# Will this change to a Trainium2 kernel pass its check?

The kernel runs 3 model parts in a row (fnetb, mingru, cerebras) on the 8 cores of one Trainium2 chip. It is written with Tile and Bass and kept as a source tree under src/, which a build step joins into one file. The check builds it, runs it in the instruction-level simulator with the race detector on, and compares the outputs with a reference. The source before the change passes.

## The change

~~~diff
--- a/src/cerebras/finish.py
+++ b/src/cerebras/finish.py
@@ -13,7 +13,7 @@
     for r in range(8):
         ins = c.PE.matmul(out, lhsT=mem["ident"][:], rhs=mem["parts"][:, r, :], start=False, stop=r == 7)
     wait(c.DVE, c.pe, c.pe.by(ins))
-    v = c.dve.by(c.DVE.tensor_tensor(mem["y_own"][:], out, mem["x_own"][:, 0:192], op=A.add))
+    v = c.dve.by(c.DVE.tensor_tensor(mem["y_own"][:], out, mem["x_own"][:], op=A.add))
     wait(c.POOL, c.dve, v)
     c.links.to_root(2, lambda r: mem["all_y"][:, r, :], mem["y_own"][:])
     c.holds(c.pe, *c.names("parts", "ident", "ones", "end_bias"), c.bank[4])
--- a/src/cerebras/intake.py
+++ b/src/cerebras/intake.py
@@ -1,4 +1,3 @@
-from concourse import bass
 from src.common import norm
 from src.common.flip import gained
 from src.common.tick import wait
@@ -6,12 +5,10 @@
 def normalize(core, arrived):
     c, x = core, core.mem["row_in"]
     pieces = [x[:, 0:384], x[:, 384:768]]
-    v = norm.stats(c, pieces, EPS, True, [(c.pool, arrived)] * 2)
+    v = norm.stats(c, pieces, EPS, True, [(c.pool, arrived)] * 2, of="_in")
     wait(c.ACT, c.pool, arrived)
-    counts = norm.scale(c, pieces, True, v)
-    offset = (c.DVE.partition_id() % 4) * 192
-    c.dve.by(c.DVE.tensor_copy(c.mem["x_slice"][:], x[:, bass.ds(offset, 192)]))
-    c.holds(c.dve, x, c.mem["x_slice"])
+    counts = norm.scale(c, pieces, True, v, of="_in")
+    c.holds(c.dve, x)
     c.holds(c.act, x)
     return counts
 def flip(core, counts):
@@ -22,7 +19,7 @@
     for h in (0, 1):
         for i in range(3):
             at = 128 * (3 * h + i)
-            ins = c.PE.matmul(c.bank[h][:, 64 * i : 64 * i + 64], lhsT=mem["rows"][:, at : at + 128], rhs=mem["pick"][:], start=True, stop=True)
+            ins = c.PE.matmul(c.bank[h][:, 64 * i : 64 * i + 64], lhsT=mem["rows_in"][:, at : at + 128], rhs=mem["ident"][0:64, 0:64], start=True, stop=True)
         flipped.append(c.pe.by(ins))
     for h, eng, tick in ((0, c.DVE, c.dve), (1, c.ACT, c.act)):
         wait(eng, c.pe, flipped[h])
@@ -31,6 +28,6 @@
                 ins = gained(c, h, mem["h_t"][:, j, :], c.bank[h][:, 64 * i : 64 * i + 64], c.columns.col(GAIN, j), c.columns.col(BIAS, j))
         tick.by(ins)
         c.holds(tick, mem["h_t"], c.bank[h], mem["cols"])
-    c.holds(c.pe, *c.names("rows", "pick"), c.bank[0], c.bank[1])
+    c.holds(c.pe, *c.names("rows_in", "ident"), c.bank[0], c.bank[1])
     return [c.dve.now, c.act.now]
 
--- a/src/cerebras/out.py
+++ b/src/cerebras/out.py
@@ -1,7 +1,9 @@
+from src.common.arena import F32
 from src.common.tick import wait
 def project(core):
     c, mem, out = core, core.mem, core.bank[0][:, 0:192]
     w = c.stream.use("co")
+    wait(c.PE, c.pool, c.sliced)
     c.PE.matmul(out, lhsT=mem["ident"][:], rhs=mem["x_slice"][:], start=True, stop=False)
     c.PE.matmul(out, lhsT=mem["ones"][:], rhs=mem["o_bias"][:], start=False, stop=False)
     wait(c.PE, *c.links.mix.now)
@@ -14,13 +16,14 @@
     c.holds(c.pe, *c.names("ident", "x_slice", "ones", "o_bias", "all_mix"), c.bank[0])
     return v
 def exchange(core, summed):
-    c, mem, x = core, core.mem, core.mem["x_own"]
+    c, mem, x = core, core.mem, core.mem["x_sent"]
     out = c.bank[0][:, 0:192]
     wait(c.DVE, c.pe, summed)
     c.DVE.tensor_copy(x[:, 0:192], out)
-    v = c.dve.by(c.DVE.bn_stats(x[:, 192:198], out))
+    v = c.dve.by(c.DVE.bn_stats(x[:, 192:204].bitcast(F32), out))
+    c.dve.by(c.DVE.tensor_copy(mem["x_own"][:], out))
     wait(c.POOL, c.dve, v)
     c.links.gather(c.links.x, mem["all_x"][:], x[:])
-    c.holds(c.dve, x, c.bank[0])
+    c.holds(c.dve, x, mem["x_own"], c.bank[0])
     c.holds(c.pool, x, mem["all_x"])
 
--- a/src/cerebras/plan.py
+++ b/src/cerebras/plan.py
@@ -1,14 +1,15 @@
 from src.common.arena import BF, F32
 TENSORS = {
     "v_bias": ("const", 5440, (1, 384), BF), "o_bias": ("const", 6208, (1, 192), BF), "ones32": ("const", 6592, (128, 1), F32),
-    "pick": ("const", 6624, (128, 64), BF), "parity": ("const", 6752, (128, 192), BF),
+    "parity": ("const", 6624, (128, 192), BF),
     "flipped_keys": ("keys", 0, (128, 192, 128), BF), "values": ("values", 0, (128, 96, 256), BF),
-    "row_in": ("act", 16896, (128, 768), BF), "all_mix": ("act", 25728, (128, 8, 192), BF), "parts": ("act", 25728, (128, 8, 192), BF),
-    "all_x": ("act", 6144, (128, 8, 198), F32), "h_t": ("act", 3072, (128, 12, 64), BF), "q_t": ("act", 4608, (128, 192), BF),
-    "k_t": ("act", 4992, (128, 192), BF), "qk": ("act", 5376, (128, 192), F32), "new_v": ("act", 23040, (64, 384), BF),
-    "spread": ("act", 23808, (64, 3, 64), BF), "scores": ("act", 0, (128, 192), F32), "weights": ("act", 768, (64, 384), F32),
-    "twice": ("act", 24192, (64, 3, 2, 128), BF), "weights_t": ("act", 37728, (128, 2, 192), BF), "mix_t": ("act", 38496, (128, 192), BF),
-    "x_own": ("act", 28800, (128, 198), F32), "end_bias": ("act", 30368, (1, 192), BF),
+    "row_in": ("act", 16896, (64, 768), BF), "rows_in": ("act", 23040, (64, 768), BF), "stat_in": ("act", 39584, (64, 8), F32),
+    "raw_in": ("act", 39616, (64, 12), F32), "all_mix": ("act", 25728, (128, 8, 192), BF), "parts": ("act", 25728, (128, 8, 192), BF),
+    "all_x": ("act", 6144, (128, 8, 204), BF), "x_sent": ("act", 29600, (128, 204), BF), "h_t": ("act", 3072, (128, 12, 64), BF), "q_t": ("act", 4608, (128, 192), BF),
+    "k_t": ("act", 4992, (128, 192), BF), "qk": ("act", 5376, (128, 192), F32), "new_v": ("act", 24576, (64, 384), BF),
+    "spread": ("act", 25344, (64, 3, 64), BF), "scores": ("act", 0, (128, 192), F32), "weights": ("act", 768, (64, 384), F32),
+    "twice": ("act", 23040, (64, 3, 2, 128), BF), "weights_t": ("act", 37728, (128, 2, 192), BF), "mix_t": ("act", 38496, (128, 192), BF),
+    "x_own": ("act", 28800, (128, 192), F32), "end_bias": ("act", 30368, (1, 192), BF),
     "x_slice": ("act", 30752, (128, 192), BF), "peak": ("act", 31136, (64, 16), F32), "y_own": ("act", 31200, (128, 192), BF),
     "wide_rows": ("act", 31584, (128, 1536), BF), "h2_t": ("act", 0, (128, 12, 128), BF), "hidden3": ("act", 3072, (128, 6, 128), BF),
     "partial": ("act", 34656, (128, 1536), BF), "all_y": ("act", 0, (128, 8, 192), BF),
--- a/src/cerebras/prepare.py
+++ b/src/cerebras/prepare.py
@@ -1,17 +1,14 @@
-from concourse import bass
 from src.common import consts
 from src.common.tick import wait
 def load(core):
     consts.put(core, core.late, core.ACT, [("v_bias", consts.row(core, "cerebras_b_v")), ("o_bias", consts.row(core, "cerebras_b_o"))])
 def build(core):
     c, V, mem = core, core.DVE, core.mem
-    half = V.partition_id() % 2
     V.memset(mem["ones32"][:], 1.0)
-    c.dve.by(V.tensor_copy(mem["pick"][:], mem["ident"][:, bass.ds(half * 64, 64)]))
     v = c.dve.by(V.memset(mem["parity"][:], 0.0))
     wait(V, c.dve, v)
     on = mem["parity"][:].rearrange("p (q f) -> p q f", f=2)
     V.memset(on[0:64, :, 0], 1.0)
     c.dve.by(V.memset(on[64:128, :, 1], 1.0))
-    c.holds(c.dve, *c.names("ones32", "pick", "parity", "ident"))
+    c.holds(c.dve, *c.names("ones32", "parity"))
 
--- a/src/cerebras/widen.py
+++ b/src/cerebras/widen.py
@@ -1,4 +1,5 @@
 from src.common import norm
+from src.common.arena import F32
 from src.common.flip import gained
 from src.common.tick import wait
 from src.cerebras.config import EPS, MLP_BIAS, MLP_GAIN
@@ -6,7 +7,7 @@
     c, mem, x, rows = core, core.mem, core.mem["all_x"], core.mem["wide_rows"]
     for eng in (c.DVE, c.ACT):
         wait(eng, *c.links.x.now)
-    v = norm.aggregate(c, x[:, :, 192:198], EPS, True)
+    v = norm.aggregate(c, x[:, :, 192:204].bitcast(F32), EPS, True)
     wait(c.ACT, c.dve, v)
     wait(c.DVE, c.dve, v)
     ready = [None] * 4
--- a/src/common/core.py
+++ b/src/common/core.py
@@ -10,7 +10,7 @@
         self.PE, self.ACT, self.DVE, self.POOL, self.SP = nc.tensor, nc.scalar, nc.vector, nc.gpsimd, nc.sync
         self.pe, self.act, self.dve, self.pool = (Tick(tc, n) for n in ("pe", "act", "dve", "pool"))
         self.first, self.small, self.late = (Tick(tc, n) for n in ("first", "small", "late"))
-        self.cached = [Tick(tc, f"cached{i}") for i in range(4)]
+        self.cached = [Tick(tc, f"cached{i}") for i in range(6)]
         self.table = [Tick(tc, f"table{i}") for i in range(5)]
         self.mem = Arena(nc)
         self.bank = self.mem.banks
--- a/src/common/exchange.py
+++ b/src/common/exchange.py
@@ -13,7 +13,8 @@
         self.core = core
         self.sent, self.lent, self.cast, self.read = (tick(n) for n in ("sent", "lent", "cast", "read"))
         self.pair, self.shared = ([tick(f"{n}{e}") for e in range(4)] for n in ("pair", "shared"))
-        self.ends, self.rows, self.mix, self.x, self.parts = (tick(n) for n in ("ends_in", "rows_in", "mix_in", "x_in", "parts_in"))
+        self.ends, self.mix, self.x, self.parts = (tick(n) for n in ("ends_in", "mix_in", "x_in", "parts_in"))
+        self.rows, self.slices = tick("rows_in"), tick("slices_in")
         self.hello = tick("hello")
         self.root = [tick(f"root{i}") for i in range(3)]
         self.reads = dict.fromkeys(range(8), 0)
@@ -51,10 +52,10 @@
         to = route(arm, rank)
         self.core.POOL.remote_dma(theirs, mine, arrived.sem, self.read.sem, **to)
         return engines(to)
-    def fan_out(self, theirs, mine):
-        G = self.core.POOL
-        send = lambda arm, rank: sum(self.transfer(arm, r, self.rows, theirs, mine) for r in (7, 6, 5, 4, 3, 2, 1, 0)) if rank == 0 else 0
-        return self.arms(send, lambda rank: G.wait_ge(self.rows.sem, 16 if rank < 4 else 8))
+    def fan_out(self, arrived, theirs, mine):
+        G, transfer = self.core.POOL, self.transfer
+        send = lambda arm, rank: sum(transfer(arm, r, arrived, theirs, mine(r)) for r in range(8)) if rank == 0 else 0
+        return self.arms(send, lambda rank: G.wait_ge(arrived.sem, 16 if rank < 4 else 8))
     def to_root(self, i, theirs, mine):
         G, arrived = self.core.POOL, self.root[i]
         send = lambda arm, rank: self.transfer(arm, 0, arrived, theirs(rank), mine)
--- a/src/common/norm.py
+++ b/src/common/norm.py
@@ -5,8 +5,8 @@
 IDENTITY = mybir.ActivationFunctionType.Identity
 def halves(core):
     return [core.bank[h][:, 0:384] for h in (0, 1)]
-def stats(core, pieces, eps, centred, ready=(), keep=None):
-    c, raw = core, core.mem["raw"]
+def stats(core, pieces, eps, centred, ready=(), keep=None, of=""):
+    c, raw = core, core.mem["raw" + of]
     for i in (0, 1):
         if ready:
             wait(c.DVE, *ready[i])
@@ -21,9 +21,9 @@
         c.kept = a
     wait(c.DVE, c.dve, v)
     c.holds(c.dve, raw)
-    return aggregate(c, raw[:], eps, centred)
-def aggregate(core, raw, eps, centred):
-    c, st = core, core.mem["stat"]
+    return aggregate(c, raw[:], eps, centred, of)
+def aggregate(core, raw, eps, centred, of=""):
+    c, st = core, core.mem["stat" + of]
     v = c.dve.by(c.DVE.bn_aggr(st[:, 0:2], raw))
     wait(c.DVE, c.dve, v)
     if not centred:
@@ -35,21 +35,21 @@
         v = c.dve.by(c.DVE.tensor_scalar(st[:, 3:4], st[:, 0:1], st[:, 2:3], -1.0, op0=A.mult, op1=A.mult))
     c.holds(c.dve, st)
     return v
-def on_dve(core, out, piece, centred):
-    c, st = core, core.mem["stat"]
+def on_dve(core, out, piece, centred, of=""):
+    c, st = core, core.mem["stat" + of]
     if centred:
         return c.dve.by(c.DVE.tensor_scalar(out, piece, st[:, 0:1], st[:, 2:3], op0=A.subtract, op1=A.mult))
     return c.dve.by(c.DVE.tensor_scalar(out, piece, st[:, 2:3], None, op0=A.mult))
-def on_act(core, out, piece, centred):
-    c, st = core, core.mem["stat"]
+def on_act(core, out, piece, centred, of=""):
+    c, st = core, core.mem["stat" + of]
     return c.act.by(c.ACT.activation(out, piece, IDENTITY, bias=st[:, 3:4] if centred else 0.0, scale=st[:, 2:3]))
-def scale(core, pieces, centred, counted):
-    c, st, rows = core, core.mem["stat"], core.mem["rows"]
+def scale(core, pieces, centred, counted, of=""):
+    c, st, rows = core, core.mem["stat" + of], core.mem["rows" + of]
     wait(c.ACT, c.dve, counted)
     wait(c.DVE, c.dve, counted)
     wait(c.DVE, c.act, c.kept)
-    a = on_act(c, rows[:, 384:768], pieces[1], centred)
-    d = on_dve(c, rows[:, 0:384], pieces[0], centred)
+    a = on_act(c, rows[:, 384:768], pieces[1], centred, of)
+    d = on_dve(c, rows[:, 0:384], pieces[0], centred, of)
     c.holds(c.dve, st, rows)
     c.holds(c.act, st, rows)
     return d, a
--- a/src/common/stream.py
+++ b/src/common/stream.py
@@ -1,6 +1,6 @@
 from src.common.arena import REGION
 from src.common.tick import Tick, wait, waits
-UNIT, UNITS, SEMS, DEPTH = 1536, REGION["ring"][1] // 1536, 24, 6
+UNIT, UNITS, SEMS, DEPTH = 1536, REGION["ring"][1] // 1536, 24, 5
 class Load:
     def __init__(self, name, source, shape, units, at):
         self.name, self.source, self.shape, self.units, self.at = name, source, shape, units, at
@@ -32,7 +32,7 @@
                     return
                 self.hold()
                 waits(c.SP, c.free[row[4]])
-                tick = c.cached[len(self.flying) % 4]
+                tick = c.cached[len(self.flying) % len(c.cached)]
                 self.flying.append((tick, tick.by(c.SP.dma_start(out=row[3], in_=row[1]), 16)))
                 c.holds(tick, row[2])
             elif not self.ring_load(row):
--- a/src/mingru/carry.py
+++ b/src/mingru/carry.py
@@ -1,4 +1,5 @@
 from concourse import bass, mybir
+from src.common import ring
 from src.common.tick import wait
 A = mybir.AluOpType
 def in_order(core, tile, width):
@@ -17,22 +18,40 @@
     return v
 def exchange(core, v):
     c, mem = core, core.mem
+    bank = ring.take(c, 7)
+    wait(c.PE, c.dve, v)
+    w = c.pe.by(c.PE.transpose(bank[0:12, 0:128], mem["step"][:], mem["ident32"][:]))
+    wait(c.DVE, c.pe, w)
+    v = c.dve.by(c.DVE.tensor_copy(mem["step_t"][:], bank[0:12, 0:128]))
+    ring.done(c, 7, c.dve)
     wait(c.POOL, c.dve, v)
-    c.links.gather(c.links.ends, mem["steps"][:], mem["step"][:])
-    c.holds(c.pool, mem["step"])
-def combine(core):
-    c, V, steps, out = core, core.DVE, core.mem["steps"], core.mem["carries"]
+    c.links.gather(c.links.ends, mem["steps_t"][:], mem["step_t"][:])
+    c.holds(c.pe, *c.names("step", "ident32"), bank)
+    c.holds(c.dve, mem["step_t"])
+    c.holds(c.pool, mem["step_t"])
+def receive(core):
+    c, mem = core, core.mem
+    bank = ring.take(c, 7)
+    wait(c.PE, *c.links.ends.now)
+    for r in range(8):
+        ins = c.PE.transpose(bank[:, 12 * r : 12 * r + 12], mem["steps_t"][:, r, :], mem["ident32"][0:12, 0:12])
+    c.holds(c.pe, mem["steps_t"], mem["ident32"], bank)
+    return c.pe.by(ins)
+def combine(core, received):
+    c, V, out = core, core.DVE, core.mem["carries"]
+    steps = c.bank[7][:, 0:96].rearrange("p (r k) -> p r k", r=8)
     both = lambda g, at: steps[:, 2 * g : 2 * g + 2, at : at + 6]
     slot = lambda g: out[:, g, :].rearrange("p (h c) -> p h c", h=2)
     pid = V.partition_id()
     V.memset(out[:, 0, :], 0.0)
-    wait(V, *c.links.ends.now)
+    wait(V, c.pe, received)
     v = c.dve.by(V.tensor_copy(slot(1), both(0, 6)))
     for g in (1, 2):
         wait(V, c.dve, v)
         v = c.dve.by(V.tensor_tensor(slot(g + 1), slot(g), both(g, 0), op=A.mult))
         wait(V, c.dve, v)
         v = c.dve.by(V.tensor_tensor(slot(g + 1), slot(g + 1), both(g, 6), op=A.add))
+    ring.done(c, 7, c.dve)
     wait(V, c.dve, v)
     entering = out[:].rearrange("p g c -> p (g c)")[:, bass.ds(pid * 6, 6)]
     first, second = in_order(c, c.mem["carry"], 6)
@@ -41,6 +60,6 @@
     v = c.dve.by(V.tensor_tensor(second, entering, ends[:, 0:6], op=A.mult))
     wait(V, c.dve, v)
     v = c.dve.by(V.tensor_tensor(second, second, ends[:, 6:12], op=A.add))
-    c.holds(c.dve, steps, out, *c.names("carry", "last"))
+    c.holds(c.dve, out, *c.names("carry", "last"))
     return v
 
--- a/src/mingru/gates.py
+++ b/src/mingru/gates.py
@@ -7,7 +7,7 @@
 A, SIGMOID = mybir.AluOpType, mybir.ActivationFunctionType.Sigmoid
 def weight(core, name, f):
     return lambda k: core.stream.by_name[f"{name}{k // 2}"].tensor[:, k % 2, 128 * f : 128 * f + 128]
-def forget_and_feed(core, xt):
+def forget_and_feed(core, xt, between):
     c, mem = core, core.mem
     for k in range(3):
         c.stream.use(f"gf{k}")
@@ -28,6 +28,7 @@
         fed = c.dve.by(c.DVE.scalar_tensor_tensor(feed, bank[:, 256:512], c.columns.col(U_BIAS, f), drop, op0=A.add, op1=A.mult))
         ring.done(c, i, c.dve)
         scanned.append(scan.local(c, f, decay, feed, fed))
+        between(f)
     c.stream.free(*(f"g{n}{k}" for n in "fu" for k in range(3)))
     c.holds(c.pe, xt, *c.bank[5:8])
     c.holds(c.act, *c.names("decay", "drop", "forget_bias"), *c.bank[5:8])
--- a/src/mingru/plan.py
+++ b/src/mingru/plan.py
@@ -5,8 +5,8 @@
     "decay": ("values", LATER + 12288, (128, 2, 256), F32), "drop": ("values", LATER + 14336, (128, 2, 256), F32),
     "feed": ("values", LATER + 16384, (128, 2, 256), F32), "side": ("values", LATER + 18432, (128, 6, 256), BF),
     "trail": ("values", LATER + 21504, (128, 2, 256), BF), "last": ("values", LATER + 22528, (128, 2, 12), F32),
-    "step": ("values", LATER + 22624, (128, 12), F32), "steps": ("values", LATER + 22688, (128, 8, 12), F32),
-    "carries": ("values", LATER + 23072, (128, 4, 12), F32), "carry": ("values", LATER + 23264, (128, 2, 6), F32), "opened": ("act", 3072, (128, 2, 512), BF),
+    "step": ("values", LATER + 22624, (128, 12), F32), "carries": ("values", LATER + 23072, (128, 4, 12), F32),
+    "carry": ("values", LATER + 23264, (128, 2, 6), F32), "step_t": ("act", 23040, (12, 128), F32), "steps_t": ("act", 23552, (12, 8, 128), F32), "opened": ("act", 3072, (128, 2, 512), BF),
     "forget_bias": ("const", 5376, (128, 12), F32), "out_bias": ("const", 3840, (1, 768), BF),
 }
 def pairs(ins, name):
--- a/src/plan.py
+++ b/src/plan.py
@@ -13,9 +13,9 @@
     ins, values = core.ins, core.mem["values"]
     keys = lambda first, last: cerebras.keys(ins, first, last)
     early, later = (lambda a, b: cerebras.values(ins, values, a, b, "values, first half")), (lambda a, b: cerebras.values(ins, values, a, b, "values, second half"))
-    rows = fnetb.tables(ins) + fnetb.up(ins) + keys(0, 2) + fnetb.down(ins) + early(0, 4)
-    rows += mingru.gates(ins) + early(4, 8) + mingru.sides(ins) + keys(2, 8)
-    rows += mingru.up(ins) + keys(8, 10) + mingru.down(ins) + keys(10, 16) + later(8, 12)
-    rows += cerebras.heads(ins) + later(12, 16) + cerebras.dense(ins)
+    gates = mingru.gates(ins)
+    rows = fnetb.tables(ins) + fnetb.up(ins) + keys(0, 2) + fnetb.down(ins) + keys(2, 8) + gates[:4] + early(0, 8)
+    rows += gates[4:] + mingru.sides(ins) + mingru.up(ins) + mingru.down(ins) + keys(8, 16) + later(8, 16)
+    rows += cerebras.heads(ins) + cerebras.dense(ins)
     core.stream.list(rows)
 
--- a/src/schedule.py
+++ b/src/schedule.py
@@ -71,7 +71,7 @@
     return sums.share(c, e, xt, flip(c, xt, norm.scale(c, pieces, centred, v), gain, bias))
 def gates_part(c, gather):
     mem = c.mem
-    c.keys.flip("aaa")
+    c.keys.flip("aaaaaa")
     summed = sums.receive(c, 1)
     c.stream.pump()
     v = norm.stats(c, norm.halves(c), fnetb.EPS, True, summed)
@@ -79,7 +79,7 @@
     v = finish.mean_square(c, kept, mingru.EPS)
     pieces = [mem["keep"][:, 384 * h : 384 * h + 384] for h in (0, 1)]
     wait(c.ACT, c.dve, kept[1])
-    c.keys.flip("aaaaaa")
+    c.keys.flip("aaaaaaaaaaaa")
     scaled = norm.scale(c, pieces, False, v)
     ready = sums.share(c, 1, mem["xt1"], flip(c, mem["xt1"], scaled, mingru.GAIN))
     c.links.to_root(0, lambda r: gather[128 * r : 128 * r + 128, :], mem["keep"][:])
@@ -90,12 +90,13 @@
     waits(c.PE, ready[0])
     begun = sides.begin(c, mem["xt1"])
     waits(c.PE, ready[1])
-    carry.exchange(c, carry.join(c, gates.forget_and_feed(c, mem["xt1"])))
+    joined = carry.join(c, gates.forget_and_feed(c, mem["xt1"], lambda f: None))
     sided = sides.end(c, mem["xt1"], begun)
+    carry.exchange(c, joined)
     c.stream.pump()
+    c.keys.flip("aaaaaaaa")
+    counts = trail.trail(c, carry.combine(c, carry.receive(c)), sided)
     c.keys.flip("aaaa")
-    counts = trail.trail(c, carry.combine(c), sided)
-    c.keys.flip("aaaaa")
     c.stream.pump()
     product = lambda s: out.product(c, s, "go", 6, lambda f: (c.dve, counts[s, f]), "out_bias")
     sums.send(c, 2, product(1))
@@ -117,8 +118,10 @@
     a, d = sums.copy(c, 0, c.mem["keep"], [n for _, n in summed])
     wait(c.POOL, c.act, a)
     wait(c.POOL, c.dve, d)
-    v = c.links.fan_out(c.mem["row_in"][:], c.mem["keep"][:])
-    c.holds(c.pool, *c.names("keep", "row_in"))
+    keep = c.mem["keep"]
+    v = c.links.fan_out(c.links.rows, c.mem["row_in"][:], lambda r: keep[64 * (r % 2) : 64 * (r % 2) + 64, :])
+    c.sliced = c.links.fan_out(c.links.slices, c.mem["x_slice"][:], lambda r: keep[:, 192 * (r % 4) : 192 * (r % 4) + 192])
+    c.holds(c.pool, *c.names("keep", "row_in", "x_slice"))
     return v
 def attention(c, arrived, gather):
     mem = c.mem
@@ -142,4 +145,10 @@
     mixed = mix.cached(c, weights.columns(c, d, a))
     preload.preload(c, F.Gelu_apprx_tanh)
     mix.exchange(c, mixed)
+    first_used_later(c)
+def first_used_later(c):
+    tensors = c.names("x_sent", "x_own", "all_x", "end_bias", "wide_rows", "h2_t", "hidden3", "partial", "parts", "y_own", "all_y")
+    c.POOL.clobber_nop([c.POOL.lower_ap(t[:]) for t in tensors])
+    c.pool.by(c.POOL.nop())
+    c.holds(c.pool, *tensors)
 
~~~

## Review

The diff adds or moves many tiles by byte offset: rows_in, stat_in, raw_in, x_sent, step_t, steps_t, new_v, spread, twice and parity in src/cerebras/plan.py and src/mingru/plan.py. The question for this search over src: which tiles sit in the regions act and const, at which offsets and shapes, and which of them overlap the moved tiles?

~~~text
$ grep -rnE '"(act|const)", |REGION' src
src/common/arena.py:3:REGION = {"const": (0, 7168), "keys": (7168, 49152), "values": (56320, 49152), "ring": (105472, 67584), "act": (173056, 39744)}
src/common/arena.py:12:        start, size = REGION[region]
src/common/core.py:11:        self.pe, self.act, self.dve, self.pool = (Tick(tc, n) for n in ("pe", "act", "dve", "pool"))
src/common/stream.py:1:from src.common.arena import REGION
src/common/stream.py:3:UNIT, UNITS, SEMS, DEPTH = 1536, REGION["ring"][1] // 1536, 24, 6
src/common/shared.py:3:    "xt0": ("act", 0, (128, 2, 6, 128), BF), "xt1": ("act", 3072, (128, 2, 6, 128), BF), "hidden": ("act", 6144, (128, 12, 256), BF),
src/common/shared.py:4:    "send": ("act", 12288, (128, 768), BF), "rows": ("act", 13824, (128, 768), BF), "keep": ("act", 15360, (128, 768), BF),
src/common/shared.py:5:    **{f"recv{e}": ("act", 16896 + 1536 * e, (128, 768), BF) for e in range(4)},
src/common/shared.py:6:    "stat": ("act", 39424, (128, 8), F32), "raw": ("act", 39456, (128, 12), F32), "spare": ("act", 39520, (128, 8), F32),
src/common/shared.py:7:    "square_sums": ("act", 39552, (128, 2), F32),
src/common/consts.py:5:    "ident32": ("const", 0, (128, 128), F32), "ident": ("const", 512, (128, 128), BF), "ones": ("const", 1984, (1, 128), BF), "hello": ("const", 2240, (128, 16), BF),
src/common/columns.py:5:PLAN = {"cols": ("const", 1024, (128, 112), F32), "vecs": ("const", 1472, (112, 128), BF)}
src/fnetb/plan.py:7:    "wide": ("values", LATER + 9216, (128, 768), F32), "gain_row": ("act", 23040, (1, 768), BF), "bias_row": ("act", 24576, (1, 768), BF),
src/fnetb/plan.py:8:    "down_bias": ("const", 2304, (1, 768), BF),
src/mingru/plan.py:9:    "carries": ("values", LATER + 23072, (128, 4, 12), F32), "carry": ("values", LATER + 23264, (128, 2, 6), F32), "opened": ("act", 3072, (128, 2, 512), BF),
src/mingru/plan.py:10:    "forget_bias": ("const", 5376, (128, 12), F32), "out_bias": ("const", 3840, (1, 768), BF),
src/cerebras/plan.py:3:    "v_bias": ("const", 5440, (1, 384), BF), "o_bias": ("const", 6208, (1, 192), BF), "ones32": ("const", 6592, (128, 1), F32),
src/cerebras/plan.py:4:    "pick": ("const", 6624, (128, 64), BF), "parity": ("const", 6752, (128, 192), BF),
src/cerebras/plan.py:6:    "row_in": ("act", 16896, (128, 768), BF), "all_mix": ("act", 25728, (128, 8, 192), BF), "parts": ("act", 25728, (128, 8, 192), BF),
src/cerebras/plan.py:7:    "all_x": ("act", 6144, (128, 8, 198), F32), "h_t": ("act", 3072, (128, 12, 64), BF), "q_t": ("act", 4608, (128, 192), BF),
src/cerebras/plan.py:8:    "k_t": ("act", 4992, (128, 192), BF), "qk": ("act", 5376, (128, 192), F32), "new_v": ("act", 23040, (64, 384), BF),
src/cerebras/plan.py:9:    "spread": ("act", 23808, (64, 3, 64), BF), "scores": ("act", 0, (128, 192), F32), "weights": ("act", 768, (64, 384), F32),
src/cerebras/plan.py:10:    "twice": ("act", 24192, (64, 3, 2, 128), BF), "weights_t": ("act", 37728, (128, 2, 192), BF), "mix_t": ("act", 38496, (128, 192), BF),
src/cerebras/plan.py:11:    "x_own": ("act", 28800, (128, 198), F32), "end_bias": ("act", 30368, (1, 192), BF),
src/cerebras/plan.py:12:    "x_slice": ("act", 30752, (128, 192), BF), "peak": ("act", 31136, (64, 16), F32), "y_own": ("act", 31200, (128, 192), BF),
src/cerebras/plan.py:13:    "wide_rows": ("act", 31584, (128, 1536), BF), "h2_t": ("act", 0, (128, 12, 128), BF), "hidden3": ("act", 3072, (128, 6, 128), BF),
src/cerebras/plan.py:14:    "partial": ("act", 34656, (128, 1536), BF), "all_y": ("act", 0, (128, 8, 192), BF),
~~~

The result listed the act and const tiles: src/fnetb/plan.py line 7 puts gain_row at 23040 and bias_row at 24576, the bytes that src/cerebras/plan.py and src/mingru/plan.py now hand to rows_in, step_t and steps_t. The question for the file src/fnetb/plan.py: what else is declared there, in values, and which stream rows does it build?

~~~text
$ cat -n src/fnetb/plan.py | sed -n '1,60p'
1	from src.common.arena import BF, F32
2	LATER = 24576
3	TENSORS = {
4	    "cos_t": ("values", 0, (128, 2, 1024), BF), "sin_t": ("values", 4096, (128, 2, 1024), BF), "x_cols": ("values", 8192, (128, 8, 384), BF),
5	    "angles": ("values", 14336, (128, 8, 512), BF), "x_rows": ("values", LATER, (128, 768), BF), "mixed": ("values", LATER + 3072, (128, 3, 512), BF),
6	    "gain_rows": ("values", LATER + 6144, (128, 768), BF), "bias_rows": ("values", LATER + 7680, (128, 768), BF),
7	    "wide": ("values", LATER + 9216, (128, 768), F32), "gain_row": ("act", 23040, (1, 768), BF), "bias_row": ("act", 24576, (1, 768), BF),
8	    "down_bias": ("const", 2304, (1, 768), BF),
9	}
10	def tables(ins):
11	    return [(f"{t}_d", ins[f"fnetb_{t}_d"].rearrange("(c p) d -> p c d", p=128), (128, 3, 768), 3) for t in ("cos", "sin")]
12	def up(ins):
13	    w = ins["fnetb_w_m0up"]
14	    return [(f"fup{k}", w[128 * k : 128 * k + 128, :], (128, 1536), 2) for k in range(6)]
15	def down(ins):
16	    w = ins["fnetb_w_m0down"].rearrange("(k c p) d -> k p c d", p=128, c=2)
17	    return [(f"fdown{k}", w[k], (128, 2, 768), 2) for k in range(6)]
~~~

It showed cos_t, sin_t, x_cols and angles in the lower half of values, which moved rows also fill, and the row builders of the stream. The hunk of src/common/core.py raises the cached ticks to 6; that of src/common/stream.py cuts DEPTH to 5 and indexes the cached ticks modulo their number. The question for that file: what do DEPTH, hold and the cached row branch wait for, and can an earlier cached row block the ring rows behind it?

~~~text
$ cat -n src/common/stream.py | sed -n '1,80p'
1	from src.common.arena import REGION
2	from src.common.tick import Tick, wait, waits
3	UNIT, UNITS, SEMS, DEPTH = 1536, REGION["ring"][1] // 1536, 24, 6
4	class Load:
5	    def __init__(self, name, source, shape, units, at):
6	        self.name, self.source, self.shape, self.units, self.at = name, source, shape, units, at
7	        self.tensor, self.landed, self.ready, self.freed = None, None, 0, None
8	class Stream:
9	    def __init__(self, core):
10	        self.core, self.landed = core, [Tick(core.tc, f"load{i}") for i in range(SEMS)]
11	        self.rows, self.loads, self.by_name, self.next, self.head, self.issued = [], [], {}, 0, 0, 0
12	        self.flying = []
13	    def list(self, rows):
14	        for row in rows:
15	            if len(row) == 5:
16	                self.rows.append(row)
17	                continue
18	            name, source, shape, units = row
19	            if self.head % UNITS + units > UNITS:
20	                self.head += UNITS - self.head % UNITS
21	            load = Load(name, source, shape, units, self.head)
22	            self.head += units
23	            self.rows.append(load)
24	            self.loads.append(load)
25	            self.by_name[name] = load
26	    def pump(self, most=99):
27	        c = self.core
28	        for _ in range(min(most, len(self.rows) - self.next)):
29	            row = self.rows[self.next]
30	            if isinstance(row, tuple):
31	                if row[4] not in c.free:
32	                    return
33	                self.hold()
34	                waits(c.SP, c.free[row[4]])
35	                tick = c.cached[len(self.flying) % 4]
36	                self.flying.append((tick, tick.by(c.SP.dma_start(out=row[3], in_=row[1]), 16)))
37	                c.holds(tick, row[2])
38	            elif not self.ring_load(row):
39	                return
40	            self.next += 1
41	    def hold(self):
42	        if len(self.flying) >= DEPTH:
43	            wait(self.core.SP, *self.flying[-DEPTH])
44	    def ring_load(self, load):
45	        c, i = self.core, self.issued
46	        over = [x for x in self.loads[:i] if x.at < load.at + load.units - UNITS and x.at + x.units > load.at - UNITS]
47	        if i >= SEMS:
48	            over.append(self.loads[i - SEMS])
49	        if any(x.freed is None for x in over):
50	            return False
51	        self.hold()
52	        load.tensor = c.mem.place(load.name, "ring", load.at % UNITS * UNIT, load.shape)
53	        for x in over:
54	            wait(c.SP, c.pe, x.freed)
55	        load.landed = self.landed[i % SEMS]
56	        load.ready = load.landed.by(c.SP.dma_start(out=load.tensor[:], in_=load.source), 16)
57	        self.flying.append((load.landed, load.ready))
58	        c.holds(load.landed, load.tensor)
59	        self.issued += 1
60	        return True
61	    def use(self, name):
62	        load = self.by_name[name]
63	        assert load.tensor is not None, f"{name} has not been issued: its place is still taken"
64	        wait(self.core.PE, load.landed, load.ready)
65	        return load.tensor
66	    def free(self, *names):
67	        for name in names:
68	            load = self.by_name[name]
69	            load.freed = self.core.pe.n
70	            self.core.holds(self.core.pe, load.tensor)
~~~

Those lines showed that hold waits for the load DEPTH places back and that a cached row stops the queue until its label is in c.free. The question, across src: where are c.free, c.cached, stat, gain_row, bias_row, row_in, x_slice and pick used, so that the readers of these tiles can be found?

~~~text
$ grep -rnE '\.free\[|c\.cached|\.cached\b|"pick"|gain_row"|bias_row"|"x_slice"|"row_in"|"steps|fan_out|x_own|"stat"|"end_bias|norm\.(stats|aggregate|scale)' src
src/schedule.py:70:    v = norm.stats(c, pieces, eps, centred, ready, keep)
src/schedule.py:71:    return sums.share(c, e, xt, flip(c, xt, norm.scale(c, pieces, centred, v), gain, bias))
src/schedule.py:77:    v = norm.stats(c, norm.halves(c), fnetb.EPS, True, summed)
src/schedule.py:83:    scaled = norm.scale(c, pieces, False, v)
src/schedule.py:120:    v = c.links.fan_out(c.mem["row_in"][:], c.mem["keep"][:])
src/schedule.py:121:    c.holds(c.pool, *c.names("keep", "row_in"))
src/schedule.py:137:    scored = scores.cached(c, c.keys, q)
src/schedule.py:142:    mixed = mix.cached(c, weights.columns(c, d, a))
src/common/norm.py:26:    c, st = core, core.mem["stat"]
src/common/norm.py:39:    c, st = core, core.mem["stat"]
src/common/norm.py:44:    c, st = core, core.mem["stat"]
src/common/norm.py:47:    c, st, rows = core, core.mem["stat"], core.mem["rows"]
src/common/core.py:13:        self.cached = [Tick(tc, f"cached{i}") for i in range(4)]
src/common/core.py:20:        self.listed = [self.pe, self.act, self.dve, self.pool, self.first, self.small, self.late, *self.cached]
src/common/stream.py:34:                waits(c.SP, c.free[row[4]])
src/common/stream.py:35:                tick = c.cached[len(self.flying) % 4]
src/common/shared.py:6:    "stat": ("act", 39424, (128, 8), F32), "raw": ("act", 39456, (128, 12), F32), "spare": ("act", 39520, (128, 8), F32),
src/common/exchange.py:54:    def fan_out(self, theirs, mine):
src/fnetb/tokens.py:29:    c.free["values, first half"] = [c.pe.now]
src/fnetb/tables.py:21:    rows = (("gain_row", "fnetb_g_b0"), ("bias_row", "fnetb_b_b0"), ("down_bias", "fnetb_b_m0down"))
src/fnetb/tables.py:33:    c.holds(c.pe, *c.names("ones", "gain_row", "bias_row"), *c.bank[0:4])
src/fnetb/plan.py:7:    "wide": ("values", LATER + 9216, (128, 768), F32), "gain_row": ("act", 23040, (1, 768), BF), "bias_row": ("act", 24576, (1, 768), BF),
src/fnetb/finish.py:8:    c, st, V, counts = core, core.mem["stat"], core.DVE, []
src/fnetb/finish.py:22:    c, mem, st = core, core.mem, core.mem["stat"]
src/mingru/trail.py:17:    c.free["values, second half"] = [c.dve.now]
src/mingru/plan.py:8:    "step": ("values", LATER + 22624, (128, 12), F32), "steps": ("values", LATER + 22688, (128, 8, 12), F32),
src/mingru/carry.py:21:    c.links.gather(c.links.ends, mem["steps"][:], mem["step"][:])
src/mingru/carry.py:24:    c, V, steps, out = core, core.DVE, core.mem["steps"], core.mem["carries"]
src/cerebras/mix.py:12:    waits(c.PE, [t.now for t in c.cached])
src/cerebras/intake.py:7:    c, x = core, core.mem["row_in"]
src/cerebras/intake.py:9:    v = norm.stats(c, pieces, EPS, True, [(c.pool, arrived)] * 2)
src/cerebras/intake.py:11:    counts = norm.scale(c, pieces, True, v)
src/cerebras/intake.py:13:    c.dve.by(c.DVE.tensor_copy(c.mem["x_slice"][:], x[:, bass.ds(offset, 192)]))
src/cerebras/intake.py:14:    c.holds(c.dve, x, c.mem["x_slice"])
src/cerebras/intake.py:25:            ins = c.PE.matmul(c.bank[h][:, 64 * i : 64 * i + 64], lhsT=mem["rows"][:, at : at + 128], rhs=mem["pick"][:], start=True, stop=True)
src/cerebras/intake.py:34:    c.holds(c.pe, *c.names("rows", "pick"), c.bank[0], c.bank[1])
src/cerebras/widen.py:9:    v = norm.aggregate(c, x[:, :, 192:198], EPS, True)
src/cerebras/widen.py:18:        c.holds(tick, x, rows, mem["stat"])
src/cerebras/plan.py:4:    "pick": ("const", 6624, (128, 64), BF), "parity": ("const", 6752, (128, 192), BF),
src/cerebras/plan.py:6:    "row_in": ("act", 16896, (128, 768), BF), "all_mix": ("act", 25728, (128, 8, 192), BF), "parts": ("act", 25728, (128, 8, 192), BF),
(52 lines in all)
~~~

It showed that src/fnetb/tables.py line 33 holds gain_row and bias_row on PE, src/fnetb/tokens.py line 29 frees the first half of values, and mix.py line 12 waits for each cached tick. The question for src/common/exchange.py, from the fan_out and slices hunks: how do gather and fan_out order a remote write against the receiver's own earlier accesses, and do two fan-outs keep separate counts?

~~~text
$ cat -n src/common/exchange.py | sed -n '1,80p'
1	from concourse.libnrt import PhysicalAddress
2	from concourse.replica_groups import get_dma_mask_from_physical, logical_to_physical_core_id
3	from src.common.tick import Tick, wait
4	ARMS = 128
5	def route(arm, rank):
6	    there = PhysicalAddress.from_phys(logical_to_physical_core_id(arm.logical - arm.logical % 8 + rank))
7	    return dict(pid=there.pnc, routing_id=there.rid, dma_engine_mask=get_dma_mask_from_physical(arm.pa.phys, there.phys))
8	def engines(to):
9	    return bin(to["dma_engine_mask"]).count("1")
10	class Links:
11	    def __init__(self, core):
12	        tick = lambda name: Tick(core.tc, name, fresh=True)
13	        self.core = core
14	        self.sent, self.lent, self.cast, self.read = (tick(n) for n in ("sent", "lent", "cast", "read"))
15	        self.pair, self.shared = ([tick(f"{n}{e}") for e in range(4)] for n in ("pair", "shared"))
16	        self.ends, self.rows, self.mix, self.x, self.parts = (tick(n) for n in ("ends_in", "rows_in", "mix_in", "x_in", "parts_in"))
17	        self.hello = tick("hello")
18	        self.root = [tick(f"root{i}") for i in range(3)]
19	        self.reads = dict.fromkeys(range(8), 0)
20	    def to_pair(self, arrived, read, theirs, mine):
21	        c = self.core
22	        for arm in c.POOL.switch_core_id(n=ARMS):
23	            c.POOL.remote_dma(theirs, mine, arrived.sem, read.sem, **route(arm, arm.logical % 8 ^ 1))
24	        arrived.arrives(16)
25	        read.arrives(16)
26	        return c.pool.by(c.POOL.nop())
27	    def gather(self, arrived, theirs, mine):
28	        self.broadcast(arrived, theirs, mine, repeat="R p f -> S p R f")
29	    def scatter(self, arrived, theirs, mine):
30	        self.broadcast(arrived, theirs, mine, rearrange="R p (S f) -> S p R f")
31	    def broadcast(self, arrived, theirs, mine, **pattern):
32	        c, G = self.core, self.core.POOL
33	        G.remote_dma_broadcast_einops(theirs, mine, arrived.sem, self.cast.sem, **pattern)
34	        self.cast.arrives(G.remote_dma_broadcast_local_sem_inc)
35	        arrived.arrives(16)
36	        wait(G, *self.cast.now)
37	        c.pool.by(G.nop())
38	    def arms(self, send, landed=None):
39	        c, after = self.core, dict(self.reads)
40	        for arm in c.POOL.switch_core_id(n=ARMS):
41	            rank = arm.logical % 8
42	            sent = send(arm, rank)
43	            after[rank] = self.reads[rank] + sent
44	            if sent:
45	                c.POOL.wait_ge(self.read.sem, after[rank])
46	            if landed:
47	                landed(rank)
48	        self.reads = after
49	        return c.pool.by(c.POOL.nop())
50	    def transfer(self, arm, rank, arrived, theirs, mine):
51	        to = route(arm, rank)
52	        self.core.POOL.remote_dma(theirs, mine, arrived.sem, self.read.sem, **to)
53	        return engines(to)
54	    def fan_out(self, theirs, mine):
55	        G = self.core.POOL
56	        send = lambda arm, rank: sum(self.transfer(arm, r, self.rows, theirs, mine) for r in (7, 6, 5, 4, 3, 2, 1, 0)) if rank == 0 else 0
57	        return self.arms(send, lambda rank: G.wait_ge(self.rows.sem, 16 if rank < 4 else 8))
58	    def to_root(self, i, theirs, mine):
59	        G, arrived = self.core.POOL, self.root[i]
60	        send = lambda arm, rank: self.transfer(arm, 0, arrived, theirs(rank), mine)
61	        return self.arms(send, lambda rank: G.wait_ge(arrived.sem, 96) if rank == 0 else None)
62	    def greet(self):
63	        c, t = self.core, self.core.mem["hello"]
64	        v = c.dve.by(c.DVE.memset(t[:, 0:8], 0.0))
65	        wait(c.POOL, c.dve, v)
66	        send = lambda arm, rank: self.transfer(arm, rank ^ 1, self.hello, t[:, 8:16], t[:, 0:8])
67	        self.arms(send, lambda rank: c.POOL.wait_ge(self.hello.sem, 16))
68	        c.holds(c.dve, t)
69	        c.holds(c.pool, t)
~~~

Line 33 of src/fnetb/tables.py, printed by the search, holds gain_row and bias_row on PE at bytes that step_t, steps_t and rows_in now share. The question for src/fnetb/tables.py: who writes the two rows, when does PE read them last, and which tick counts that read?

~~~text
$ cat -n src/fnetb/tables.py | sed -n '1,60p'
1	from concourse import bass
2	from src.common import consts
3	from src.common.tick import wait
4	def load(core):
5	    c, mem, ins = core, core.mem, core.ins
6	    pid = c.SP.partition_id()
7	    half = pid % 2
8	    x = ins["fnetb_x"].rearrange("(c p) d -> p c d", p=128)
9	    for i in (0, 1):
10	        at, k = slice(512 * i, 512 * i + 512), slice(4 * i, 4 * i + 4)
11	        for name in ("cos_t", "sin_t"):
12	            for slot, first in ((0, half * 128), (1, (1 - half) * 128)):
13	                source = ins[f"fnetb_{name}"][bass.ds(first, 128), at]
14	                c.table[2 * i].by(c.SP.dma_start(out=mem[name][:, slot, at], in_=source), 16)
15	        c.holds(c.table[2 * i], *c.names("cos_t", "sin_t"))
16	        c.table[2 * i + 1].by(c.SP.dma_start(out=mem["x_cols"][:, k, :], in_=x[:, k, bass.ds(half * 384, 384)]), 16)
17	        c.holds(c.table[2 * i + 1], mem["x_cols"])
18	    c.table[4].by(c.SP.dma_start(out=mem["x_rows"][:], in_=ins["fnetb_x"][bass.ds(pid * 128, 128), :]), 16)
19	    c.holds(c.table[4], mem["x_rows"])
20	def load_rows(core):
21	    rows = (("gain_row", "fnetb_g_b0"), ("bias_row", "fnetb_b_b0"), ("down_bias", "fnetb_b_m0down"))
22	    for i, (name, source) in enumerate(rows):
23	        consts.put(core, core.first if i < 2 else core.late, core.ACT, [(name, consts.row(core, source))])
24	def spread_rows(core):
25	    c, mem = core, core.mem
26	    wait(c.PE, *c.first.now)
27	    for i, name in enumerate(("gain", "bias")):
28	        for h in (0, 1):
29	            bank, at = c.bank[2 * i + h], slice(384 * h, 384 * h + 384)
30	            v = c.pe.by(c.PE.matmul(bank[:, 0:384], lhsT=mem["ones"][:], rhs=mem[f"{name}_row"][:, at], start=True, stop=True))
31	            wait(c.ACT, c.pe, v)
32	            c.turned.append((c.act, c.act.by(c.ACT.copy(mem[f"{name}_rows"][:, at], bank[:, 0:384]))))
33	    c.holds(c.pe, *c.names("ones", "gain_row", "bias_row"), *c.bank[0:4])
34	    c.holds(c.act, *c.names("gain_rows", "bias_rows"), *c.bank[0:4])
~~~

The search showed flip, stats, scale, fan_out and the cached readers in src/schedule.py, whose hunks raise two of the flips to six and twelve and append first_used_later. The question for src/schedule.py: in which order do the parts run from the tables up to carry.combine, and which pumps, waits and holds stand between them?

~~~text
$ cat -n src/schedule.py | sed -n '18,97p'
18	    gathers = [c.nc.dram_tensor(f"gather{i}", [1024, 768], BF) for i in (0, 1)]
19	    with c.section("up to attention"):
20	        fnet_layer(c)
21	        gates_part(c, gathers[0])
22	        gated_part(c)
23	        attention(c, hand_over(c), gathers[1])
24	    stores.store(c, outs[0][:, :], gathers[0][:, :])
25	    stores.store(c, outs[1][:, :], gathers[1][:, :])
26	    with c.section("output and mlp"):
27	        last.load(c)
28	        output.exchange(c, output.project(c))
29	        c.stream.pump()
30	        dense.down(c, dense.up(c, widen.flip(c, widen.normalize(c))))
31	        last.finish(c)
32	    stores.store(c, outs[2][:, :], c.mem["all_y"][:].rearrange("p r d -> p (r d)"))
33	def fnet_layer(c):
34	    tables.load(c)
35	    consts.load(c)
36	    c.columns.load()
37	    c.stream.pump(most=8)
38	    tables.load_rows(c)
39	    biases.load(c)
40	    prepare.load(c)
41	    c.stream.pump()
42	    consts.build(c)
43	    tables.spread_rows(c)
44	    c.links.greet()
45	    preload.prepare(c)
46	    angles.turn(c, 0)
47	    angles.turn(c, 1)
48	    for k in range(8):
49	        if k + 2 < 8:
50	            angles.turn(c, k + 2)
51	        tokens.add(c, k)
52	    ready = tokens.evacuate(c)
53	    sums.send(c, 0, columns.product(c, 1, ready))
54	    columns.product(c, 0, ready)
55	    preload.preload(c, F.Gelu_apprx_tanh)
56	    c.columns.build()
57	    biases.build(c)
58	    c.keys.flip("aa")
59	    summed = sums.receive(c, 0)
60	    c.stream.pump()
61	    xt = c.mem["xt0"]
62	    c.keys.flip("aaaa")
63	    ready = turn_over(c, 0, summed, fnetb.EPS, True, xt, fnetb.GAIN, fnetb.BIAS)
64	    hid = up.up(c, xt, ready)
65	    c.stream.pump()
66	    sums.send(c, 1, down.product(c, 1, xt, hid))
67	    down.product(c, 0, xt, hid)
68	def turn_over(c, e, ready, eps, centred, xt, gain, bias=None, keep=None):
69	    pieces = norm.halves(c)
70	    v = norm.stats(c, pieces, eps, centred, ready, keep)
71	    return sums.share(c, e, xt, flip(c, xt, norm.scale(c, pieces, centred, v), gain, bias))
72	def gates_part(c, gather):
73	    mem = c.mem
74	    c.keys.flip("aaa")
75	    summed = sums.receive(c, 1)
76	    c.stream.pump()
77	    v = norm.stats(c, norm.halves(c), fnetb.EPS, True, summed)
78	    kept = finish.rows(c, v)
79	    v = finish.mean_square(c, kept, mingru.EPS)
80	    pieces = [mem["keep"][:, 384 * h : 384 * h + 384] for h in (0, 1)]
81	    wait(c.ACT, c.dve, kept[1])
82	    c.keys.flip("aaaaaa")
83	    scaled = norm.scale(c, pieces, False, v)
84	    ready = sums.share(c, 1, mem["xt1"], flip(c, mem["xt1"], scaled, mingru.GAIN))
85	    c.links.to_root(0, lambda r: gather[128 * r : 128 * r + 128, :], mem["keep"][:])
86	    c.holds(c.pool, mem["keep"], gather)
87	    c.holds(c.dve, mem["keep"])
88	    c.holds(c.act, mem["keep"])
89	    preload.preload(c, F.Sigmoid)
90	    waits(c.PE, ready[0])
91	    begun = sides.begin(c, mem["xt1"])
92	    waits(c.PE, ready[1])
93	    carry.exchange(c, carry.join(c, gates.forget_and_feed(c, mem["xt1"])))
94	    sided = sides.end(c, mem["xt1"], begun)
95	    c.stream.pump()
96	    c.keys.flip("aaaa")
97	    counts = trail.trail(c, carry.combine(c), sided)
~~~

src/common/exchange.py showed gather as a broadcast with a wait on the sender's own cast tick, and greet between ranks r and r^1; the diff gives the two fan-outs separate ticks; tables.py showed PE reading both rows without any message; schedule.py printed the order up to carry.combine. Open hazard: a fast core's ends broadcast lands in steps_t over bias_row on a slow core. The question in lib: does remote_dma_broadcast_einops make senders wait for receivers?

~~~text
$ grep -rnE 'remote_dma_broadcast|race.?detect|happens.?before|vector.?clock' lib/concourse
(library or docs, not printed)
~~~

The search gave the declaration of the broadcast, in lib/concourse/bass.py line 811, and did not show whether senders wait; a comment at lib/concourse/timeline_sim.py line 191 speaks of a detector for each core. The question for the docs: how does a detector place a remote delivery relative to the receiver's own earlier reads?

~~~text
$ grep -rnE '[Rr]emote.*(race|order|arriv|deliver|receiv|wait)|(race|deliver|receiver).*([Rr]emote|other core|another core)|broadcast_einops' docs
(library or docs, not printed)
~~~

docs/trainium-docs/collectives.md line 380 asks for a handshake that covers the peer ahead of a remote DMA into it, since the peer may not have entered the kernel yet; the detector's rule was not shown. The question for lib/concourse/race_detector.pyi, named in the lib search: does a remote write count as ordered by the sender's history or by the receiver's, and when is it a race?

~~~text
$ grep -rnE '[Rr]emote|deliver|peer|other core|another core|cross|receiv|inherit|barrier' lib/concourse/race_detector.pyi
(library or docs, not printed)
~~~

The stub's line 74 describes a sender's clock that travels with a remote DMA, and line 247 declares a check for cycles across cores; the printed lines give no explicit rule for a first delivery. The question over src: which messages between cores come before the ends gather, do any join different pairs, and where do section, barrier and clobber stand?

~~~text
$ grep -rnE 'links\.[a-z_]+|def section|barrier|clobber|collective|tc\.(tile_)?critical|remote_dma' src
src/schedule.py:44:    c.links.greet()
src/schedule.py:85:    c.links.to_root(0, lambda r: gather[128 * r : 128 * r + 128, :], mem["keep"][:])
src/schedule.py:120:    v = c.links.fan_out(c.mem["row_in"][:], c.mem["keep"][:])
src/schedule.py:126:    c.links.to_root(1, lambda r: gather[128 * r : 128 * r + 128, :], mem["keep"][:])
src/common/sums.py:24:        wait(eng, *c.links.sent.now)
src/common/sums.py:28:    c.links.to_pair(c.links.pair[e], c.links.sent, into[:], out[:])
src/common/sums.py:32:    wait(c.PE, *c.links.pair[e].now)
src/common/sums.py:42:    c.links.to_pair(c.links.shared[e], c.links.lent, xt[:, 1], xt[:, 0])
src/common/sums.py:44:    return [ready, [c.links.shared[e].now]]
src/common/flip.py:24:        wait(eng, *c.links.lent.now)
src/common/core.py:27:    def section(self, name):
src/common/core.py:42:        self.ctx = c.tc.tile_critical(name=self.name, done=self.done)
src/common/exchange.py:23:            c.POOL.remote_dma(theirs, mine, arrived.sem, read.sem, **route(arm, arm.logical % 8 ^ 1))
src/common/exchange.py:33:        G.remote_dma_broadcast_einops(theirs, mine, arrived.sem, self.cast.sem, **pattern)
src/common/exchange.py:34:        self.cast.arrives(G.remote_dma_broadcast_local_sem_inc)
src/common/exchange.py:52:        self.core.POOL.remote_dma(theirs, mine, arrived.sem, self.read.sem, **to)
src/mingru/carry.py:21:    c.links.gather(c.links.ends, mem["steps"][:], mem["step"][:])
src/mingru/carry.py:29:    wait(V, *c.links.ends.now)
src/cerebras/mix.py:24:    waits(c.POOL, [c.links.sent.now, c.links.lent.now])
src/cerebras/mix.py:26:    c.links.gather(c.links.mix, mem["all_mix"][:], mem["mix_t"][:])
src/cerebras/widen.py:8:        wait(eng, *c.links.x.now)
src/cerebras/finish.py:9:    c.links.scatter(c.links.parts, mem["parts"][:], mem["partial"][:])
src/cerebras/finish.py:12:    wait(c.PE, *c.links.parts.now)
src/cerebras/finish.py:18:    c.links.to_root(2, lambda r: mem["all_y"][:, r, :], mem["y_own"][:])
src/cerebras/out.py:7:    wait(c.PE, *c.links.mix.now)
src/cerebras/out.py:23:    c.links.gather(c.links.x, mem["all_x"][:], x[:])
~~~

Before the ends gather the list shows greet, to_pair through sums.py and to_root(0), where rank 0 alone waits for arrivals; src has no barrier by that search, and x_sent to all_x, parts and mix come later, as does fan_out. The question for lib/concourse/bass.py from line 811, the declaration the lib search pointed to: does the broadcast itself wait for the receivers?

~~~text
$ cat -n lib/concourse/bass.py | sed -n '800,870p'
(library or docs, not printed)
~~~

The lines from bass.py show a thin wrapper whose barrier parameters default to None, and the call in src/common/exchange.py line 33 passes no barrier; the Rust body was not seen. No printed message orders a slow pair's reads of bias_row before a fast pair's ends broadcast into steps_t, unless the sender is rank 0. The question for the run: does the detector report those bytes as a race?

## Verdict

1. The change moves steps from values (LATER+22688) to steps_t at act 23552, shape (12, 8, 128) F32: 8*128*4 = 4096 bytes, up to 27648. fnetb/plan.py line 7 has gain_row at 23040 and bias_row at 24576, each 768*2 = 1536 bytes, so steps_t covers gain_row from 23552 and the whole of bias_row, on partition 0.
2. tables.py line 30 reads both rows on PE after a wait for c.first. Local order is closed: the new exchange waits c.pe before copying step_t, and POOL waits for that copy.
3. Most of the other cores' writes are not covered. Before the ends gather, greet and to_pair (exchange.py lines 66 and 23) link only r and r^1. In to_root(0) only rank 0 waits for arrivals (line 61), and fan_out comes later. The broadcast at line 33 passes no barrier. Core 2 can therefore write steps_t on core 7 with no order after core 7's matmuls or row loads.
4. all_mix at 25728 also overlaps bias_row, but follows to_root(0) and fan_out, which join the eight cores.
5. The slices have their own tick with counts 16 or 8; hold with DEPTH 5 and six cached ticks leaves no reuse in flight. rows_in and twice share bytes with steps_t later, with lifetimes not fully read. The flip counts, the key row order and the bitcasts stay open and weigh less.
6. Outcome: likely a data race on steps_t over bias_row or gain_row.

Forecast: data race.

## The check

~~~text
tile_stack_fnetb_mingru_cerebras.py: 52 modules, 1634 lines
E   concourse.bass_interp.WorkerRaceCondition: Worker process crashed during simulation: 1 (exit code 1), 2 (exit code 1), 3 (exit code 1), 4 (exit code 1), 5 (exit code 1), 6 (exit code 1), 7 (exit code 1), 8 (exit code 1)
E   Worker 1 raised bass_rust.RaceCondition: Multi-core race on timed_kernel/steps_t_138: prior op issued by core 0, current op issued by core 4 (detected on core 0)
E   WRITE(timed_kernel/steps_t_138) without proper synchronization with prior op READ(timed_kernel/bias_row_124) which is core 0 PE instruction #4, but this WRITE is only synchronized with core 0 PE instructions through #0.
E   Prior Instruction I-285 :  PE Matmult out=[dt.float32@bank3_set:[[512, 128], [1, 384]]] in=[dt.bfloat16@timed_kernel/bias_row_124_set+384:[[768, 1], [1, 384]], dt.bfloat16@timed_kernel/ones_96_set:[[128, 1], [1, 128]]] start_tensor_calc=True stop_tensor_calc=True tile_size=(32, 128) tile_position=(0, 0)  update:S[pe]++1 layer=timed_kernel
E   Current Instruction I-3212 :  PL RemoteDMABroadcastHostgenTriggerAnt wait:S[dve]>=63 out=[dt.float32@timed_kernel/steps_t_138_set:[[1024, 12], [1, 1024]]] in=[dt.float32@timed_kernel/step_t_137_set:[[128, 12], [1, 128]]] contiguous_bytes=512 remote_sem=155 remote_sem_name=ends_in local_sem_update=SyncUpdate(sync_type='semaphore', id=145, ant_name='cast', update_mode='sem-add-imm', update_value=16, update_reg=None) src_stride_d=0 src_stride_i=262144 src_stride_j=0 dst_stride_s=512 dst_stride_i=262144 dst_stride_j=0 dim_i=12 dim_j=1 dst_shared=False cce=0 cce_dtype=0 replica_group_size=8 port_peer_only=False  layer=timed_kernel
E   Prior READ AP: PhysicalAccessPattern(ap=[[768, 1], [1, 384]], offset=384, dtype=dt.bfloat16, dynamic_ap_info=None, memref='timed_kernel/bias_row_124', memsetref='timed_kernel/bias_row_124_set', shape_register=None, bass_ap=None)
E   Current WRITE AP: PhysicalAccessPattern(ap=[[1024, 12], [1, 128]], offset=512, dtype=dt.float32, dynamic_ap_info=None, memref='timed_kernel/steps_t_138', memsetref='timed_kernel/steps_t_138_set', shape_register=None, bass_ap=None)
E   Shadow view of prior READ:50
E   Shadow view of current WRITE:735
E   Prior Instruction Traceback:
E     File "test_sim_stack_fnetb_mingru_cerebras.py", line 1161, in test_tile_stack_fnetb_mingru_cerebras
E       _rtest()
E     File "test_sim_stack_fnetb_mingru_cerebras.py", line 867, in test_tile_stack_fnetb_mingru_cerebras
E       _ret = tile_stack_fnetb_mingru_cerebras_kernel(tc, ins, outs)
E     File "src/main.py:17, in tile_stack_fnetb_mingru_cerebras_kernel
E       schedule__run(tc, ins, outs)
E     File "src/schedule.py:20, in schedule__run
E       schedule__fnet_layer(c)
E     File "src/schedule.py:43, in schedule__fnet_layer
E       fnetb_tables__spread_rows(c)
E     File "src/fnetb/tables.py:30, in fnetb_tables__spread_rows
E       v = c.pe.by(c.PE.matmul(bank[:, 0:384], lhsT=mem["ones"][:], rhs=mem[f"{name}_row"][:, at], start=True, stop=True))
E   Current Instruction Traceback:
E     File "test_sim_stack_fnetb_mingru_cerebras.py", line 1161, in test_tile_stack_fnetb_mingru_cerebras
E       _rtest()
E     File "test_sim_stack_fnetb_mingru_cerebras.py", line 867, in test_tile_stack_fnetb_mingru_cerebras
E       _ret = tile_stack_fnetb_mingru_cerebras_kernel(tc, ins, outs)
E     File "src/main.py:17, in tile_stack_fnetb_mingru_cerebras_kernel
E       schedule__run(tc, ins, outs)
E     File "src/schedule.py:21, in schedule__run
E       schedule__gates_part(c, gathers[0])
E     File "src/schedule.py:95, in schedule__gates_part
E       mingru_carry__exchange(c, joined)
E     File "src/mingru/carry.py:28, in mingru_carry__exchange
E       c.links.gather(c.links.ends, mem["steps_t"][:], mem["step_t"][:])
E     File "src/common/exchange.py:29, in gather
E       self.broadcast(arrived, theirs, mine, repeat="R p f -> S p R f")
E     File "src/common/exchange.py:34, in broadcast
E       G.remote_dma_broadcast_einops(theirs, mine, arrived.sem, self.cast.sem, **pattern)
E     File "concourse/bass.py", line 830, in remote_dma_broadcast_einops
E   (The other workers' errors are in this exception's `raised`, and on stderr.)
1 failed
~~~

## Finding the cause

The run answered yes: core 4's ends broadcast writes steps_t on core 0 with no order after PE's read of bias_row there. The question for check.log: do the other workers name further tiles than steps_t, so that a patch must cover more?

~~~text
$ grep -rnE 'Multi-core race|proper synchronization|RaceCondition|Deadlock|uninitialized' check.log
31:bass_rust.RaceCondition: Multi-core race on timed_kernel/steps_t_138: prior op issued by core 5, current op issued by core 1 (detected on core 5)
95:bass_rust.RaceCondition: Multi-core race on timed_kernel/steps_t_138: prior op issued by core 6, current op issued by core 1 (detected on core 6)
159:bass_rust.RaceCondition: Multi-core race on timed_kernel/steps_t_138: prior op issued by core 7, current op issued by core 1 (detected on core 7)
223:bass_rust.RaceCondition: Multi-core race on timed_kernel/steps_t_138: prior op issued by core 1, current op issued by core 4 (detected on core 1)
287:bass_rust.RaceCondition: Multi-core race on timed_kernel/steps_t_138: prior op issued by core 4, current op issued by core 1 (detected on core 4)
351:bass_rust.RaceCondition: Multi-core race on timed_kernel/steps_t_138: prior op issued by core 0, current op issued by core 4 (detected on core 0)
415:bass_rust.RaceCondition: Multi-core race on timed_kernel/steps_t_138: prior op issued by core 2, current op issued by core 1 (detected on core 2)
479:bass_rust.RaceCondition: Multi-core race on timed_kernel/steps_t_138: prior op issued by core 3, current op issued by core 1 (detected on core 3)
541:E   concourse.bass_interp.WorkerRaceCondition: Worker process crashed during simulation: 1 (exit code 1), 2 (exit code 1), 3 (exit code 1), 4 (exit code 1), 5 (exit code 1), 6 (exit code 1), 7 (exit code 1), 8 (exit code 1)
542:E   Worker 1 raised bass_rust.RaceCondition: Multi-core race on timed_kernel/steps_t_138: prior op issued by core 0, current op issued by core 4 (detected on core 0)
543:E   WRITE(timed_kernel/steps_t_138) without proper synchronization with prior op READ(timed_kernel/bias_row_124) which is core 0 PE instruction #4, but this WRITE is only synchronized with core 0 PE instructions through #0.
~~~

The log answered that each race is on steps_t, on eight cores. A likely cure is to place the two rows apart from steps_t. The question for src/common/arena.py, whose line 3 gives act 39744 bytes: how does mem place a tensor, and does it add any order between tensors whose bytes overlap, such as a row put over wide_rows?

~~~text
$ cat -n src/common/arena.py | sed -n '1,60p'
1	from concourse import mybir
2	BF, F32 = mybir.dt.bfloat16, mybir.dt.float32
3	REGION = {"const": (0, 7168), "keys": (7168, 49152), "values": (56320, 49152), "ring": (105472, 67584), "act": (173056, 39744)}
4	END = 212800
5	class Arena:
6	    def __init__(self, nc):
7	        self.nc, self.base = nc, -(-nc.sbuf_base // 32) * 32
8	        nc.alloc_sbuf_tensor("arena", [128, END], mybir.dt.uint8)
9	        self.banks = [nc.alloc_psum_tensor(f"bank{i}", [128, 512], F32) for i in range(8)]
10	        self.at = {}
11	    def place(self, name, region, offset, shape, dtype=BF):
12	        start, size = REGION[region]
13	        n = 2 if dtype == BF else 4
14	        for d in shape[1:]:
15	            n *= d
16	        assert offset + n <= size, (name, offset + n, size)
17	        assert offset % 32 == 0, name
18	        t = self.nc.alloc_sbuf_tensor_at(name, list(shape), dtype, offset=self.base + start + offset)
19	        self.at[name] = t
20	        return t
21	    def plan(self, table):
22	        for name, row in table.items():
23	            self.place(name, *row)
24	    def __getitem__(self, name):
25	        return self.at[name]
~~~

Arena places each tensor at a fixed offset that is a multiple of 32 and adds no order of its own. The question for src/common/core.py, where the search put section at line 27 and tile_critical at line 42: what do holds and the end of a section do with overlapping tensors, and could rows laid over wide_rows be refused?

~~~text
$ cat -n src/common/core.py | sed -n '1,70p'
1	from src.common.arena import Arena
2	from src.common.columns import Columns
3	from src.common.exchange import Links
4	from src.common.stream import Stream
5	from src.common.tick import Tick
6	class Core:
7	    def __init__(self, tc, ins, outs):
8	        self.tc, self.nc, self.ins, self.outs = tc, tc.nc, ins, outs
9	        nc = tc.nc
10	        self.PE, self.ACT, self.DVE, self.POOL, self.SP = nc.tensor, nc.scalar, nc.vector, nc.gpsimd, nc.sync
11	        self.pe, self.act, self.dve, self.pool = (Tick(tc, n) for n in ("pe", "act", "dve", "pool"))
12	        self.first, self.small, self.late = (Tick(tc, n) for n in ("first", "small", "late"))
13	        self.cached = [Tick(tc, f"cached{i}") for i in range(6)]
14	        self.table = [Tick(tc, f"table{i}") for i in range(5)]
15	        self.mem = Arena(nc)
16	        self.bank = self.mem.banks
17	        self.columns = Columns(self)
18	        self.stream = Stream(self)
19	        self.links = Links(self)
20	        self.listed = [self.pe, self.act, self.dve, self.pool, self.first, self.small, self.late, *self.cached]
21	        self.listed += self.table + self.stream.landed
22	        self.together = [self.first, self.small, self.late, *self.table]
23	        self.free = {}
24	        self.evacuated = [[] for _ in range(8)]
25	        self.kept = 0
26	        self.held = {}
27	    def section(self, name):
28	        return Section(self, name)
29	    def holds(self, tick, *tensors):
30	        assert tick.n > tick.base, tick.name
31	        self.held.update({(id(t), tick.name): (tick, tick.n, t) for t in tensors})
32	    def names(self, *names):
33	        return [self.mem[n] for n in names]
34	class Section:
35	    def __init__(self, core, name):
36	        self.core, self.name = core, name
37	    def __enter__(self):
38	        c = self.core
39	        for t in c.listed:
40	            t.base, t.seen = t.n, {}
41	        self.done, c.held = {}, {}
42	        self.ctx = c.tc.tile_critical(name=self.name, done=self.done)
43	        return self.ctx.__enter__()
44	    def __exit__(self, *error):
45	        c = self.core
46	        for tick, n, t in c.held.values():
47	            n = tick.n if tick in c.together else n
48	            self.done.setdefault((tick.sem, n - tick.base), []).append(t[:])
49	        for t in c.listed:
50	            if t.n > t.base:
51	                self.done.setdefault((t.sem, t.n - t.base), [])
52	        return self.ctx.__exit__(*error)
~~~

A section's end registers each held tensor under its tick, and the printed code refuses no overlap. The question over src: which lines touch wide_rows, twice, spread and new_v, and is any of them before the ends gather in schedule order?

~~~text
$ grep -rnE '"(wide_rows|twice|spread|new_v|gain_row|bias_row)"|_row"\]' src
src/schedule.py:150:    tensors = c.names("x_sent", "x_own", "all_x", "end_bias", "wide_rows", "h2_t", "hidden3", "partial", "parts", "y_own", "all_y")
src/fnetb/tables.py:21:    rows = (("gain_row", "fnetb_g_b0"), ("bias_row", "fnetb_b_b0"), ("down_bias", "fnetb_b_m0down"))
src/fnetb/tables.py:30:            v = c.pe.by(c.PE.matmul(bank[:, 0:384], lhsT=mem["ones"][:], rhs=mem[f"{name}_row"][:, at], start=True, stop=True))
src/fnetb/tables.py:33:    c.holds(c.pe, *c.names("ones", "gain_row", "bias_row"), *c.bank[0:4])
src/fnetb/plan.py:7:    "wide": ("values", LATER + 9216, (128, 768), F32), "gain_row": ("act", 23040, (1, 768), BF), "bias_row": ("act", 24576, (1, 768), BF),
src/cerebras/mix.py:8:        c.PE.matmul(to, lhsT=mem["new_v"][:, 128 * i : 128 * i + 128], rhs=mem["spread"][:, i, :], start=i == 0, stop=False, skip_group_check=True)
src/cerebras/mix.py:19:    c.holds(c.pe, *c.names("new_v", "spread", "values", "weights_t"), out)
src/cerebras/widen.py:7:    c, mem, x, rows = core, core.mem, core.mem["all_x"], core.mem["wide_rows"]
src/cerebras/widen.py:27:            ins = c.PE.matmul(c.bank[j][:, 128 * i : 128 * i + 128], lhsT=mem["wide_rows"][:, at : at + 128], rhs=mem["ident"][:], start=True, stop=True)
src/cerebras/widen.py:37:    c.holds(c.pe, *c.names("wide_rows", "ident"), *c.bank[0:4])
src/cerebras/plan.py:9:    "k_t": ("act", 4992, (128, 192), BF), "qk": ("act", 5376, (128, 192), F32), "new_v": ("act", 24576, (64, 384), BF),
src/cerebras/plan.py:10:    "spread": ("act", 25344, (64, 3, 64), BF), "scores": ("act", 0, (128, 192), F32), "weights": ("act", 768, (64, 384), F32),
src/cerebras/plan.py:11:    "twice": ("act", 23040, (64, 3, 2, 128), BF), "weights_t": ("act", 37728, (128, 2, 192), BF), "mix_t": ("act", 38496, (128, 192), BF),
src/cerebras/plan.py:14:    "wide_rows": ("act", 31584, (128, 1536), BF), "h2_t": ("act", 0, (128, 12, 128), BF), "hidden3": ("act", 3072, (128, 6, 128), BF),
src/cerebras/weights.py:18:    out, source = mem["twice"], mem["weights"][:].rearrange("p (i s n) -> p i s n", i=3, s=2)
src/cerebras/weights.py:28:        s = c.dve.by(c.DVE.tensor_scalar(mem["spread"][:, i, :], mem["ident"][0:64, 0:64], peak[:, 12 + i : 13 + i], None, op0=A.mult))
src/cerebras/weights.py:31:    c.holds(c.dve, mem["weights"], peak, out, *c.names("spread", "ident"), c.bank[2], c.bank[3])
src/cerebras/weights.py:40:            ins = c.PE.matmul(to, lhsT=mem["twice"][:, i, s, :], rhs=mem["ident"][0:64, 0:64], start=True, stop=True)
src/cerebras/weights.py:44:    c.holds(c.pe, *c.names("twice", "ident"), c.bank[0])
src/cerebras/heads.py:41:    c.act.by(c.ACT.copy(mem["new_v"][:], out))
src/cerebras/heads.py:43:    c.holds(c.act, mem["new_v"], c.bank[0])
~~~

It answered that weights.py, heads.py and mix.py touch twice, spread and new_v, in the attention code, and that widen.py and first_used_later name wide_rows, both after the gather. No printed line puts another tile of act at 31584 to 34656. The question for the patch: does the race stop when the two rows lie at 31584 and 33120?

The detector names a WRITE of steps_t by the ends broadcast (src/mingru/carry.py line 28) from another core, unordered with a PE read of bias_row in src/fnetb/tables.py line 30. The diff to src/mingru/plan.py set it off: steps_t lies at act 23552 to 23552+4096 = 27648, over gain_row (23040 to 24576) and bias_row (24576 to 26112). The receiver's PE reads come before its own broadcast, but before the ends gather only greet, to_pair and to_root(0) carry messages, so a sender outside the pair, other than rank 0, has no message telling it that the receiver's PE has finished. The old steps tile lay in values, away from both rows. The change moved a remotely written tile over bytes that are still unordered between cores.

~~~diff
--- a/src/fnetb/plan.py
+++ b/src/fnetb/plan.py
@@ -4,7 +4,7 @@
     "cos_t": ("values", 0, (128, 2, 1024), BF), "sin_t": ("values", 4096, (128, 2, 1024), BF), "x_cols": ("values", 8192, (128, 8, 384), BF),
     "angles": ("values", 14336, (128, 8, 512), BF), "x_rows": ("values", LATER, (128, 768), BF), "mixed": ("values", LATER + 3072, (128, 3, 512), BF),
     "gain_rows": ("values", LATER + 6144, (128, 768), BF), "bias_rows": ("values", LATER + 7680, (128, 768), BF),
-    "wide": ("values", LATER + 9216, (128, 768), F32), "gain_row": ("act", 23040, (1, 768), BF), "bias_row": ("act", 24576, (1, 768), BF),
+    "wide": ("values", LATER + 9216, (128, 768), F32), "gain_row": ("act", 31584, (1, 768), BF), "bias_row": ("act", 33120, (1, 768), BF),
     "down_bias": ("const", 2304, (1, 768), BF),
 }
 def tables(ins):
~~~

The check likely passes. Rows at 31584 to 33120 and 33120 to 34656 share bytes with wide_rows, which later code of the same core writes, so a remote write should no longer meet them. What remains open is whether the fan-outs, flip counts and bitcasts hide a second fault.

~~~text
tile_stack_fnetb_mingru_cerebras.py: 52 modules, 1634 lines
E   concourse.bass_interp.WorkerRaceCondition: Worker process crashed during simulation: 3 (exit code 1), 4 (exit code 1), 5 (exit code 1), 6 (exit code 1), 7 (exit code 1), 8 (exit code 1)
E   Worker 3 raised bass_rust.RaceCondition: Multi-core race on timed_kernel/all_mix_152: prior op issued by core 2, current op issued by core 1 (detected on core 2)
E   WRITE(timed_kernel/all_mix_152) without proper synchronization with prior op READ(timed_kernel/steps_t_138) which is core 2 PE instruction #546, but this WRITE is only synchronized with core 2 PE instructions through #508.
E   Prior Instruction I-3323 :  PE Matmult out=[dt.float32@bank7_set+60:[[512, 128], [1, 12]]] in=[dt.float32@timed_kernel/ident32_94_set:[[128, 12], [1, 12]], dt.float32@timed_kernel/steps_t_138_set+640:[[1024, 12], [1, 128]]] start_tensor_calc=True stop_tensor_calc=True is_transpose=True tile_size=(32, 128) tile_position=(0, 0)  layer=timed_kernel
E   Current Instruction I-6531 :  PL RemoteDMABroadcastHostgenTriggerAnt wait:S[dve]>=149 out=[dt.bfloat16@timed_kernel/all_mix_152_set:[[1536, 128], [1, 1536]]] in=[dt.bfloat16@timed_kernel/mix_t_166_set:[[192, 128], [1, 192]]] contiguous_bytes=384 remote_sem=156 remote_sem_name=mix_in local_sem_update=SyncUpdate(sync_type='semaphore', id=145, ant_name='cast', update_mode='sem-add-imm', update_value=16, update_reg=None) src_stride_d=0 src_stride_i=262144 src_stride_j=0 dst_stride_s=384 dst_stride_i=262144 dst_stride_j=0 dim_i=128 dim_j=1 dst_shared=False cce=0 cce_dtype=0 replica_group_size=8 port_peer_only=False  layer=timed_kernel
E   Prior READ AP: PhysicalAccessPattern(ap=[[1024, 12], [1, 128]], offset=640, dtype=dt.float32, dynamic_ap_info=None, memref='timed_kernel/steps_t_138', memsetref='timed_kernel/steps_t_138_set', shape_register=None, bass_ap=None)
E   Current WRITE AP: PhysicalAccessPattern(ap=[[1536, 128], [1, 192]], offset=192, dtype=dt.bfloat16, dynamic_ap_info=None, memref='timed_kernel/all_mix_152', memsetref='timed_kernel/all_mix_152_set', shape_register=None, bass_ap=None)
E   Shadow view of prior READ:726
E   Shadow view of current WRITE:2066
E   Prior Instruction Traceback:
E     File "test_sim_stack_fnetb_mingru_cerebras.py", line 1161, in test_tile_stack_fnetb_mingru_cerebras
E       _rtest()
E     File "test_sim_stack_fnetb_mingru_cerebras.py", line 867, in test_tile_stack_fnetb_mingru_cerebras
E       _ret = tile_stack_fnetb_mingru_cerebras_kernel(tc, ins, outs)
E     File "src/main.py:17, in tile_stack_fnetb_mingru_cerebras_kernel
E       schedule__run(tc, ins, outs)
E     File "src/schedule.py:21, in schedule__run
E       schedule__gates_part(c, gathers[0])
E     File "src/schedule.py:98, in schedule__gates_part
E       counts = mingru_trail__trail(c, mingru_carry__combine(c, mingru_carry__receive(c)), sided)
E     File "src/mingru/carry.py:37, in mingru_carry__receive
E       ins = c.PE.transpose(bank[:, 12 * r : 12 * r + 12], mem["steps_t"][:, r, :], mem["ident32"][0:12, 0:12])
E   Current Instruction Traceback:
E     File "test_sim_stack_fnetb_mingru_cerebras.py", line 1161, in test_tile_stack_fnetb_mingru_cerebras
E       _rtest()
E     File "test_sim_stack_fnetb_mingru_cerebras.py", line 867, in test_tile_stack_fnetb_mingru_cerebras
E       _ret = tile_stack_fnetb_mingru_cerebras_kernel(tc, ins, outs)
E     File "src/main.py:17, in tile_stack_fnetb_mingru_cerebras_kernel
E       schedule__run(tc, ins, outs)
E     File "src/schedule.py:23, in schedule__run
E       schedule__attention(c, schedule__hand_over(c), gathers[1])
E     File "src/schedule.py:147, in schedule__attention
E       cerebras_mix__exchange(c, mixed)
E     File "src/cerebras/mix.py:26, in cerebras_mix__exchange
E       c.links.gather(c.links.mix, mem["all_mix"][:], mem["mix_t"][:])
E     File "src/common/exchange.py:29, in gather
E       self.broadcast(arrived, theirs, mine, repeat="R p f -> S p R f")
E     File "src/common/exchange.py:34, in broadcast
E       G.remote_dma_broadcast_einops(theirs, mine, arrived.sem, self.cast.sem, **pattern)
E     File "concourse/bass.py", line 830, in remote_dma_broadcast_einops
E   (The other workers' errors are in this exception's `raised`, and on stderr.)
1 failed
~~~

The result answered that the races with gain_row and bias_row are gone from the message, and named a second one: all_mix, broadcast by core 1, meets core 2's PE reads of steps_t. The question for the patch: does the check accept steps_t at 31584 to 35680, over wide_rows and partial, with the two rows back in place?

The detector now names a WRITE of all_mix by core 1's broadcast (src/cerebras/mix.py line 26), unordered with core 2's PE transposes of steps_t in src/mingru/carry.py line 37: PE #546 against known progress #508. steps_t at act 23552 with 4096 bytes ends at 27648; all_mix starts at 25728 and ends at 28800, so they share 25728 to 27648. In to_root(0), before those transposes, rank 0 alone waits for the arrivals; the fan-out after it comes from rank 0 and carries no proof that core 2 has read steps_t. The plan hunk in src/mingru/plan.py thus collides at both ends: remote writes of steps_t over earlier rows, and remote writes of all_mix over steps_t. The offset of steps_t is the fault.

~~~diff
--- a/src/fnetb/plan.py
+++ b/src/fnetb/plan.py
@@ -4,7 +4,7 @@
     "cos_t": ("values", 0, (128, 2, 1024), BF), "sin_t": ("values", 4096, (128, 2, 1024), BF), "x_cols": ("values", 8192, (128, 8, 384), BF),
     "angles": ("values", 14336, (128, 8, 512), BF), "x_rows": ("values", LATER, (128, 768), BF), "mixed": ("values", LATER + 3072, (128, 3, 512), BF),
     "gain_rows": ("values", LATER + 6144, (128, 768), BF), "bias_rows": ("values", LATER + 7680, (128, 768), BF),
-    "wide": ("values", LATER + 9216, (128, 768), F32), "gain_row": ("act", 31584, (1, 768), BF), "bias_row": ("act", 33120, (1, 768), BF),
+    "wide": ("values", LATER + 9216, (128, 768), F32), "gain_row": ("act", 23040, (1, 768), BF), "bias_row": ("act", 24576, (1, 768), BF),
     "down_bias": ("const", 2304, (1, 768), BF),
 }
 def tables(ins):
--- a/src/mingru/plan.py
+++ b/src/mingru/plan.py
@@ -6,7 +6,7 @@
     "feed": ("values", LATER + 16384, (128, 2, 256), F32), "side": ("values", LATER + 18432, (128, 6, 256), BF),
     "trail": ("values", LATER + 21504, (128, 2, 256), BF), "last": ("values", LATER + 22528, (128, 2, 12), F32),
     "step": ("values", LATER + 22624, (128, 12), F32), "carries": ("values", LATER + 23072, (128, 4, 12), F32),
-    "carry": ("values", LATER + 23264, (128, 2, 6), F32), "step_t": ("act", 23040, (12, 128), F32), "steps_t": ("act", 23552, (12, 8, 128), F32), "opened": ("act", 3072, (128, 2, 512), BF),
+    "carry": ("values", LATER + 23264, (128, 2, 6), F32), "step_t": ("act", 23040, (12, 128), F32), "steps_t": ("act", 31584, (12, 8, 128), F32), "opened": ("act", 3072, (128, 2, 512), BF),
     "forget_bias": ("const", 5376, (128, 12), F32), "out_bias": ("const", 3840, (1, 768), BF),
 }
 def pairs(ins, name):
~~~

The check likely passes. At 31584 to 31584+4096 = 35680, steps_t shares bytes with wide_rows and partial, which the later section uses and first_used_later names, and it leaves gain_row, bias_row and all_mix. A further fault in the flips, fan-outs or bitcasts stays possible.

~~~text
tile_stack_fnetb_mingru_cerebras.py: 52 modules, 1634 lines
E   concourse.bass_interp.WorkerFailure: Worker process crashed during simulation: 1 (exit code 1), 2 (exit code 1), 3 (exit code 1), 4 (exit code 1), 7 (exit code 1), 8 (exit code 1)
E   Worker 1 raised bass_rust.NonfiniteError: timed_kernel/x_sent_155 has 5 nan elements, 0.01914828431372549%
E   caused by RuntimeError: in instruction I-6793: OpDebugInfo(OpDebugInfoData { op_name: None, tensorizer_id: None, filename: Some("tile_stack_fnetb_mingru_cerebras.py"), lineno: Some(159), bass_funcname: Some("common_exchange__Links.broadcast"), kernel_name: Some("test_tile_stack_fnetb_mingru_cerebras:timed_kernel"), 
E   (The other workers' errors are in this exception's `raised`, and on stderr.)
1 failed
~~~

The result answered that the check no longer names a race; it stops at x_sent, where 5 elements are NaN: 5/(128*204) = 0.0191 percent, so the count runs over bf16 elements. The question for check.log: which tensors do the other workers name, and does the instruction or the view give the dtype?

~~~text
$ grep -rnE 'nan elements|inf elements|Nonfinite|nonfinite|raised' check.log
33:bass_rust.NonfiniteError: timed_kernel/x_sent_155 has 1 nan elements, 0.003829656862745098%
51:bass_rust.NonfiniteError: timed_kernel/x_sent_155 has 5 nan elements, 0.01914828431372549%
69:bass_rust.NonfiniteError: timed_kernel/x_sent_155 has 4 nan elements, 0.015318627450980392%
87:bass_rust.NonfiniteError: timed_kernel/x_sent_155 has 3 nan elements, 0.011488970588235293%
105:bass_rust.NonfiniteError: timed_kernel/x_sent_155 has 3 nan elements, 0.011488970588235293%
123:bass_rust.NonfiniteError: timed_kernel/x_sent_155 has 4 nan elements, 0.015318627450980392%
138:E   Worker 1 raised bass_rust.NonfiniteError: timed_kernel/x_sent_155 has 5 nan elements, 0.01914828431372549%
140:E   (The other workers' errors are in this exception's `raised`, and on stderr.)
~~~

The log answered that each listed worker names x_sent alone, with 1 to 5 NaN elements over bf16 counts, and those lines do not say whether the check takes the dtype from the view. The question for lib: where is non-finite checking described, and is it made on the access pattern an instruction reads?

~~~text
$ grep -rnE '[Nn]on-?[Ff]inite|require_finite|check_finite' lib/concourse
(library or docs, not printed)
~~~

The search showed require_finite options and a Rust stub among its lines and no rule for the dtype, which stays open; declaring x_sent and all_x as F32 would satisfy either rule. The question for src/cerebras/widen.py: which lines read all_x, by which indices, and would each need a bf16 view of its first 192 elements?

~~~text
$ cat -n src/cerebras/widen.py | sed -n '1,40p'
1	from src.common import norm
2	from src.common.arena import F32
3	from src.common.flip import gained
4	from src.common.tick import wait
5	from src.cerebras.config import EPS, MLP_BIAS, MLP_GAIN
6	def normalize(core):
7	    c, mem, x, rows = core, core.mem, core.mem["all_x"], core.mem["wide_rows"]
8	    for eng in (c.DVE, c.ACT):
9	        wait(eng, *c.links.x.now)
10	    v = norm.aggregate(c, x[:, :, 192:204].bitcast(F32), EPS, True)
11	    wait(c.ACT, c.dve, v)
12	    wait(c.DVE, c.dve, v)
13	    ready = [None] * 4
14	    for i in (0, 1):
15	        for j, scale, tick in ((2 + i, norm.on_act, c.act), (i, norm.on_dve, c.dve)):
16	            to = rows[:, 384 * j : 384 * j + 384].rearrange("p (r d) -> p r d", r=2)
17	            ready[j] = (tick, scale(c, to, x[:, 2 * j : 2 * j + 2, 0:192], True))
18	    for tick in (c.dve, c.act):
19	        c.holds(tick, x, rows, mem["stat"])
20	    return ready
21	def flip(core, ready):
22	    c, mem, flipped = core, core.mem, {}
23	    for j in (0, 2, 1, 3):
24	        wait(c.PE, *ready[j])
25	        for i in range(3):
26	            at = 384 * j + 128 * i
27	            ins = c.PE.matmul(c.bank[j][:, 128 * i : 128 * i + 128], lhsT=mem["wide_rows"][:, at : at + 128], rhs=mem["ident"][:], start=True, stop=True)
28	        flipped[j] = c.pe.by(ins)
29	    for j in range(4):
30	        eng, tick = (c.ACT, c.act) if j >= 2 else (c.DVE, c.dve)
31	        wait(eng, c.pe, flipped[j])
32	        for i in range(3):
33	            k = 3 * j + i
34	            ins = gained(c, j >= 2, mem["h2_t"][:, k, :], c.bank[j][:, 128 * i : 128 * i + 128], c.columns.col(MLP_GAIN, k), c.columns.col(MLP_BIAS, k))
35	        tick.by(ins)
36	        c.holds(tick, mem["h2_t"], mem["cols"], c.bank[j])
37	    c.holds(c.pe, *c.names("wide_rows", "ident"), *c.bank[0:4])
38	    return [c.dve.now, c.act.now]
~~~

The answer was that lines 10 and 17 read all_x: the statistics as F32, and elements 0 to 192 of two ranks as bf16. With F32 tiles, line 17 needs a bitcast of a slice. The question for lib: is bitcast defined for an access pattern from F32 to bf16 with outer strides?

~~~text
$ grep -rnE 'def bitcast|def with_dtype|\.bitcast\(.*(bfloat16|BF16|bf16)' lib/concourse
(library or docs, not printed)
~~~

The stubs ap.pyi line 86 and tensor_handle.pyi line 47 declare bitcast and print no rule for strides. A smaller patch keeps the bf16 tiles and gives the gather F32 views at both ends. The question for docs: do the pages say how bitcast acts on a view, and which dtype the finite check uses?

~~~text
$ grep -rnE 'bitcast|[Nn]on-?finite|NaN.*(view|dtype|simulat)|finite check' docs
(library or docs, not printed)
~~~

The docs lines show bitcast on PSUM tensors and one mention of AP.bitcast on the vector engine page, and no dtype rule for the finite check; the earlier search placed NonfiniteError and _count_nonfinite_bytes in lib/concourse/bass_interp_rust.pyi from line 169. The question there: does the count take the dtype of the operand an instruction reads or that of the tensor?

~~~text
$ cat -n lib/concourse/bass_interp_rust.pyi | sed -n '160,200p'
(library or docs, not printed)
~~~

The stub shows that the counting function takes a buffer, a dtype and an optional mode, not where that dtype comes from, so the rule is still open. The question for the patch: does a gather through F32 views of x_sent and all_x pass the finite check and keep the bf16 layout for widen.py?

The NonfiniteError names x_sent at Links.broadcast, with 5 of 128*204 = 26112 elements NaN on worker 1. The hunk in src/cerebras/plan.py made x_sent and all_x bf16, and src/cerebras/out.py writes six F32 statistics into elements 192 to 204 through a bitcast. The low 16 bits of an F32 word hold arbitrary mantissa bits, which as bf16 can have an all-ones exponent and read as NaN. The gather passes x[:] as bf16, so it reads these halves as numbers. The races on steps_t no longer appear. Seen as F32, the six statistics are likely finite, and a word of two finite bf16 values is finite as well, because its exponent is that of the high half. The row length stays 204*2 = 102*4 = 408 bytes.

~~~diff
--- a/src/cerebras/out.py
+++ b/src/cerebras/out.py
@@ -23,7 +23,7 @@
     v = c.dve.by(c.DVE.bn_stats(x[:, 192:204].bitcast(F32), out))
     c.dve.by(c.DVE.tensor_copy(mem["x_own"][:], out))
     wait(c.POOL, c.dve, v)
-    c.links.gather(c.links.x, mem["all_x"][:], x[:])
+    c.links.gather(c.links.x, mem["all_x"][:].bitcast(F32), x[:].bitcast(F32))
     c.holds(c.dve, x, mem["x_own"], c.bank[0])
     c.holds(c.pool, x, mem["all_x"])
 
~~~

The check likely passes: the broadcast moves the same 408 bytes per row as 102 F32 words, all likely finite, and widen.py reads the statistics as F32 and the values as bf16 as before. The risk left is a finite check that uses the declared dtype of the tile.

~~~text
tile_stack_fnetb_mingru_cerebras.py: 52 modules, 1634 lines
Relative error of output 0 in the simulator: 3.646e-03
Relative error of output 1 in the simulator: 6.318e-03
Relative error of output 2 in the simulator: 7.431e-03
1 passed
~~~

The fix was run again with one part left out at a time (lines of the changed kernel):
- src/cerebras/out.py:26: needed; without it: E   concourse.bass_interp.WorkerFailure: Worker process crashed during simulation: 1 (exit code 1), 2 (exit code 1), 3 (exit code 1), 4 (exit code 1), 7 (exit code 1), 8 (exit code 1)
- src/mingru/plan.py:9: needed; without it: E   concourse.bass_interp.WorkerRaceCondition: Worker process crashed during simulation: 1 (exit code 1), 3 (exit code 1), 4 (exit code 1), 5 (exit code 1), 6 (exit code 1), 7 (exit code 1), 8 (exit c

## Why

The change put steps_t at act 23552 to 27648, over bytes of gain_row, bias_row and all_mix. In the first run core 4's ends broadcast into steps_t raced with core 0's PE read of bias_row. With steps_t at 31584 a separate fault appeared: NonfiniteError on x_sent, whose F32 statistics the gather in src/cerebras/out.py sent as bf16; which elements were NaN is not printed. With F32 views the check passed; leaving out either edit failed again.

The verdict was right, but the first patch moved only the two rows: steps_t still overlapped all_mix, where core 1's broadcast raced with core 2's transposes of steps_t.

In these runs the tile receiving the ends broadcast raced while it overlapped gain_row, bias_row and all_mix, or all_mix alone of the three, and no race was reported where it overlapped none of them.

Read before the verdict: src/fnetb/plan.py:1-60, src/common/stream.py:1-80, src/common/exchange.py:1-80, src/fnetb/tables.py:1-60, src/schedule.py:18-97, lib/concourse/bass.py:800-870.
